# Will this change to a Trainium2 kernel pass its check?

The kernel runs 3 model parts in a row (electra, cnx2, lstm) on the 8 cores of one Trainium2 chip. It is written with Tile and Bass and kept as a source tree under src/, which a build step joins into one file. The check builds it, runs it in the instruction-level simulator with the race detector on, and compares the outputs with a reference. The source before the change passes.

## The change

~~~diff
--- a/src/cnx2/config.py
+++ b/src/cnx2/config.py
@@ -5,5 +5,6 @@
 MAIN, HALO, TAPS = 48, 3, 7
 WINDOW = MAIN + 2 * HALO
 EPS = 1e-6
+HALVES = (slice(0, 3), slice(3, 6))
 WIDTHS = (WINDOW, MAIN)
 
--- a/src/cnx2/conv.py
+++ b/src/cnx2/conv.py
@@ -1,17 +1,24 @@
-from src.common.kit import F32, P
+from src.common.kit import BF, F32, P
 from src.common.norms import row_norm
 from src.common.turns import turn
-from src.cnx2.config import DIM, EPS, KD, MAIN, TAPS
-from src.common.kit import BF
-def run(kit, work, psum, ex, b):
-    nc = kit.nc
-    taken, diag, out = kit.tile(f"taken{b}"), kit.tile(f"diag{b}"), kit.tile(f"h_out{b}")
-    ps = psum.tile([P, 1024], F32, name="conv_ps", tag="two")
-    for a in range(KD):
-        for j in range(TAPS):
-            nc.tensor.matmul(ps[0:MAIN, a * P : (a + 1) * P], lhsT=taken[a][:, j : j + MAIN], rhs=diag[:, a, j, :], start=j == 0, stop=j == TAPS - 1)
+from src.cnx2.config import DIM, EPS, HALVES, KD, MAIN, TAPS
+class Conv:
+    def __init__(self, kit, psum, b):
+        self.kit, self.b = kit, b
+        self.ps = psum.tile([P, 1024], F32, name="conv_ps", tag="two")
+    def run(self, half):
+        taken, diag = self.kit.tile(f"taken{self.b}"), self.kit.tile(f"diag{self.b}")
+        for a in range(half.start, half.stop):
+            for j in range(TAPS):
+                out = self.ps[0:MAIN, a * P : (a + 1) * P]
+                self.kit.nc.tensor.matmul(out, lhsT=taken[a][:, j : j + MAIN], rhs=diag[:, a, j, :], start=j == 0, stop=j == TAPS - 1)
+def send(kit, work, psum, ex, b, conv):
+    nc, out = kit.nc, kit.tile(f"h_out{b}")
     h = work.tile([MAIN, DIM], BF, name="c_h")
-    row_norm(kit, work, h[:], ps[0:MAIN, 0:DIM], kit.tile(f"c_g_a{b}")[:], kit.tile(f"c_b_a{b}")[:], EPS, DIM // 2)
-    nc.vector.tensor_copy(out[:], turn(kit, psum, h[:], KD))
-    ex.gather((kit.h_in[:], out[:], "R p a t -> S p R a t"))
+    row_norm(kit, work, h[:], conv.ps[0:MAIN, 0:DIM], kit.tile(f"c_g_a{b}")[:], kit.tile(f"c_b_a{b}")[:], EPS, DIM // 2)
+    for i, half in enumerate(HALVES):
+        ps = turn(kit, psum, h[:, half.start * P : half.stop * P], KD // 2)
+        copy = nc.scalar.copy if i else nc.vector.tensor_copy
+        copy(out[:, half, :], ps)
+        ex.gather((kit.h_in[:, :, half, :], out[:, half, :], "R p a t -> S p R a t"))
 
--- a/src/cnx2/down.py
+++ b/src/cnx2/down.py
@@ -1,6 +1,6 @@
 from src.common.kit import ALU, F32, P
 from src.cnx2 import grn
-from src.cnx2.config import HALO, KD, KH, MAIN, ROWS, WIDTHS, WINDOW
+from src.cnx2.config import HALO, HALVES, KD, KH, MAIN, ROWS, WIDTHS, WINDOW
 def product(kit, psum, b, hid, a, tag):
     ps = psum.tile([P, 512], F32, name=f"c_down_{tag}", tag=tag)
     for k in range(KH):
@@ -12,7 +12,7 @@
     out = kit.tile(f"y_out{b}")
     kit.nc.gpsimd.memset(out[:, 0, :, 0:HALO], 0.0)
     kit.nc.gpsimd.memset(out[:, 7, :, WINDOW - HALO :], 0.0)
-def partial(kit, work, psum, ex, b):
+def partial(kit, work, psum, ex, b, meanwhile=None):
     nc, plain, out = kit.nc, kit.plain, kit.tile(f"y_out{b}")
     lo = (WIDTHS[b] - MAIN) // 2
     size = grn.sizes(kit, work, b)
@@ -22,28 +22,33 @@
         nc.scalar.copy(plain[:, a, :], product(kit, psum, b, kit.tile(f"hid{b}"), a, "one"))
         if a == 1:
             grn.send(kit, psum, ex, b, size)
-    for a in range(KD):
-        ps = product(kit, psum, b, kit.tile(f"scaled{b}"), a, "one")
-        if a == 0:
-            inverse = grn.inverse(kit, work, psum, b)
-        by_core = lambda x: x.rearrange("p (s t) -> p s t", t=MAIN)
-        nc.vector.scalar_tensor_tensor(out[:, :, a, lo : lo + MAIN], by_core(ps), inverse[:], by_core(plain[:, a, :]), ALU.mult, ALU.add)
-    if lo:
-        nc.scalar.copy(out[:, 1:8, :, 0:lo], out[:, 0:7, :, MAIN : MAIN + lo])
-        nc.vector.tensor_copy(out[:, 0:7, :, lo + MAIN :], out[:, 1:8, :, lo : 2 * lo])
-    ex.scatter((landing(kit, b), out[:], "R p S a t -> S p R a t"))
+            if meanwhile:
+                meanwhile()
+    by_core = lambda x: x.rearrange("p (s t) -> p s t", t=MAIN)
+    for half in HALVES:
+        for a in range(half.start, half.stop):
+            ps = product(kit, psum, b, kit.tile(f"scaled{b}"), a, "one")
+            if a == 0:
+                inverse = grn.inverse(kit, work, psum, b)
+            nc.vector.scalar_tensor_tensor(out[:, :, a, lo : lo + MAIN], by_core(ps), inverse[:], by_core(plain[:, a, :]), ALU.mult, ALU.add)
+        if lo:
+            nc.scalar.copy(out[:, 1:8, half, 0:lo], out[:, 0:7, half, MAIN : MAIN + lo])
+            nc.vector.tensor_copy(out[:, 0:7, half, lo + MAIN :], out[:, 1:8, half, lo : 2 * lo])
+        ex.scatter((landing(kit, b)[:, :, half, :], out[:, :, half, :], "R p S a t -> S p R a t"))
 def reduce(kit, psum, b):
     nc, width = kit.nc, WIDTHS[b]
-    parts, xb, low = landing(kit, b), kit.tile(f"xb{b}"), kit.tile(f"u{b + 1}")
-    ps = psum.tile([P, 512], F32, name="sum_ps", tag="small")
-    total = ps[:, 0 : KD * width].rearrange("p (a t) -> p a t", a=KD)
-    for r in range(8):
-        nc.tensor.matmul(total, lhsT=kit.ident[:], rhs=parts[:, r, :, :], start=r == 0, stop=r == 7)
+    parts, xb, low, totals = landing(kit, b), kit.tile(f"xb{b}"), kit.tile(f"u{b + 1}"), []
     kit.t[f"taken{b + 1}"] = [low[:, a, :] for a in range(KD)]
+    for half in HALVES:
+        ps = psum.tile([P, 512], F32, name="sum_ps", tag="one")
+        total = ps[:, 0 : KD // 2 * width].rearrange("p (a t) -> p a t", t=width)
+        for r in range(8):
+            nc.tensor.matmul(total, lhsT=kit.ident[:], rhs=parts[:, r, half, :], start=r == 0, stop=r == 7)
+        totals += [total[:, i, :] for i in range(KD // 2)]
+        for a in range(half.start, half.stop):
+            nc.vector.scalar_tensor_tensor(low[:, a, :], totals[a], kit.c_col(f"ls{b}", a), xb[:, a, :], ALU.mult, ALU.add)
+        yield half, totals
+def keep_full(kit, b, totals):
     for a in range(KD):
-        nc.vector.scalar_tensor_tensor(low[:, a, :], total[:, a, :], kit.c_col(f"ls{b}", a), xb[:, a, :], ALU.mult, ALU.add)
-    return total
-def keep_full(kit, b, total):
-    for a in range(KD):
-        kit.nc.vector.scalar_tensor_tensor(kit.x1_full[:, a, :], total[:, a, :], kit.c_col(f"ls{b}", a), kit.tile(f"xb{b}")[:, a, :], ALU.mult, ALU.add)
+        kit.nc.vector.scalar_tensor_tensor(kit.x1_full[:, a, :], totals[a], kit.c_col(f"ls{b}", a), kit.tile(f"xb{b}")[:, a, :], ALU.mult, ALU.add)
 
--- a/src/cnx2/out.py
+++ b/src/cnx2/out.py
@@ -1,12 +1,14 @@
 from src.common.kit import BF, P
-from src.cnx2.config import DIM, KD, MAIN
-def run(kit, psum, ex):
+from src.cnx2.config import DIM, HALVES, KD, MAIN
+def turned(kit, ex, half):
+    ex.gather((kit.y1T_in[:, :, half, :], kit.u2[:, half, :], "R p a t -> S p R a t"))
+def rows(kit, psum, ex):
     nc = kit.nc
-    ex.gather((kit.y1T_in[:], kit.u2[:], "R p a t -> S p R a t"))
     ps = psum.tile([P, 1024], BF, name="turn_ps", tag="one")
     for a in range(KD):
         nc.tensor.transpose(ps[0:MAIN, a * P : (a + 1) * P], kit.u2[:, a, :], kit.ident[:])
     nc.vector.tensor_copy(kit.y1[:], ps[0:MAIN, 0:DIM])
     ex.gather((kit.y1_d, kit.y1[:], "R p d -> S (R p) d"))
-    nc.sync.dma_start(out=kit.outs[1], in_=kit.y1_d)
+def store(kit):
+    kit.store(kit.outs[1], kit.y1_d)
 
--- a/src/cnx2/up.py
+++ b/src/cnx2/up.py
@@ -1,13 +1,14 @@
 from src.common.kit import ACT, ALU, BF, F32, P
-from src.cnx2.config import KD, KH, MAIN, ROWS
+from src.cnx2.config import HALVES, KD, KH, MAIN, ROWS
 def run(kit, work, psum, b):
     nc, w, hid, squares = kit.nc, kit.tile(f"c_w_up{b}"), kit.tile(f"hid{b}"), kit.tile(f"squares{b}")
-    for m in range(KH):
-        ps = psum.tile([P, 512], F32, name="c_up_ps", tag="one")
-        for k in range(KD):
-            nc.tensor.matmul(
-                ps[:, 0:ROWS].rearrange("p (r t) -> p r t", t=MAIN), lhsT=w[:, k, m * P : (m + 1) * P], rhs=kit.h_in[:, :, k, :], start=k == 0, stop=k == KD - 1
-            )
+    banks = [psum.tile([P, 512], F32, name="c_up_ps", tag="one") for _ in range(KH)]
+    for half in HALVES:
+        for m, ps in enumerate(banks):
+            out = ps[:, 0:ROWS].rearrange("p (r t) -> p r t", t=MAIN)
+            for k in range(half.start, half.stop):
+                nc.tensor.matmul(out, lhsT=w[:, k, m * P : (m + 1) * P], rhs=kit.h_in[:, :, k, :], start=k == 0, stop=k == KD - 1)
+    for m, ps in enumerate(banks):
         nc.scalar.activation(hid[:, m, :], ps[:, 0:ROWS], ACT.Gelu_apprx_tanh, bias=kit.c_col(f"b_up{b}", m), scale=1.0)
         dump = work.tile([P, ROWS], BF, name="squared")
         nc.vector.scalar_tensor_tensor(dump[:], hid[:, m, :], 1.0, hid[:, m, :], ALU.mult, ALU.mult, accum_out=squares[:, m : m + 1])
--- a/src/common/kit.py
+++ b/src/common/kit.py
@@ -5,6 +5,7 @@
 AX = mybir.AxisListType
 CORES = 8
 P = 128
+STORE = 1024
 class Kit:
     def __init__(self, tc, ins, outs):
         whole = lambda x: x[(slice(None),) * len(x.shape)]
@@ -21,6 +22,8 @@
         if self._pid is None:
             self._pid = self.nc.sync.partition_id()
         return self._pid
+    def store(self, out, src):
+        self.nc.sync.dma_start(out=out, in_=src, max_dma_last_dim=STORE)
     def tile(self, name):
         return self.t[name] if name in self.t else self.sb[name]
 def rows(start, count):
--- a/src/electra/out.py
+++ b/src/electra/out.py
@@ -3,5 +3,5 @@
     y0 = kit.y0
     ex.gather((kit.y0_d[FIRST:, :], y0[HALO : HALO + MAIN, :], "R p d -> S (R p) d"), (kit.y0_d[0:FIRST, :], y0[WINDOW:OWN, :], "R p d -> S (R p) d"))
 def store(kit):
-    kit.nc.sync.dma_start(out=kit.outs[0], in_=kit.y0_d)
+    kit.store(kit.outs[0], kit.y0_d)
 
--- a/src/lstm/gates.py
+++ b/src/lstm/gates.py
@@ -7,7 +7,7 @@
     nc, x = kit.nc, kit.y1T_in
     for t in range(GROUPS):
         out = tiles[g][:, t * FILL * BATCH : (t + 1) * FILL * BATCH]
-        for k in range(K):
+        for k in sorted(range(K), key=lambda k: k % 6 // 3):
             nc.tensor.matmul(
                 out.rearrange("p (r w) -> p r w", r=2), lhsT=gate_columns(kit.w_in[:, k, :], g, t), rhs=x[:, 2 * q : 2 * q + 2, k % 6, :],
                 start=t == 0 and k == 0, stop=False, skip_group_check=True,
--- a/src/lstm/leave.py
+++ b/src/lstm/leave.py
@@ -15,5 +15,5 @@
     nc.vector.tensor_tensor(y2[:], v[:], kit.l_norm[:, 2, :], ALU.add)
     ex.gather((landing(kit, q), y2[:], "R (g i) c -> S (R i) (g c)", dict(i=PIECE)))
 def store(kit, q):
-    kit.nc.sync.dma_start(out=kit.outs[2][q * CHUNK * BATCH : (q + 1) * CHUNK * BATCH, :], in_=landing(kit, q))
+    kit.store(kit.outs[2][q * CHUNK * BATCH : (q + 1) * CHUNK * BATCH, :], landing(kit, q))
 
--- a/src/schedule.py
+++ b/src/schedule.py
@@ -6,8 +6,9 @@
 from src.common.psum import Banks
 from src.common.stream import Stream
 from src.electra import attention, ffn, load as electra_load, mix, out as electra_out, plan as electra_plan, qkv
-from src.cnx2 import conv, down, enter, load as cnx2_load, out as cnx2_out, plan as cnx2_plan, taps, up
-from src.cnx2.config import BLOCKS, HALO, KD, MAIN, WINDOW
+from src.cnx2 import down, enter, load as cnx2_load, out as cnx2_out, plan as cnx2_plan, taps, up
+from src.cnx2.config import BLOCKS, HALO, HALVES, KD, MAIN, WINDOW
+from src.cnx2.conv import Conv, send
 from src.lstm import load as lstm_load, plan as lstm_plan, start, tables
 from src.electra.config import HEAD, OWN
 from src.lstm.config import BATCH, CHUNK, CHUNKS, DIM, TRAIL
@@ -15,7 +16,7 @@
 ENGINES = {getattr(mybir.EngineType, x) for x in ("PE", "Activation", "DVE", "Pool", "SP")}
 def run(tc, ins, outs):
     kit = Kit(tc, ins, outs)
-    ex = Exchange(kit, 34)
+    ex = Exchange(kit, 40)
     with tc.tile_pool(name="arena", bufs=1) as pool, tc.tile_pool(name="work", bufs=2) as work, tc.tile_pool(name="banks", bufs=1, space=bass.MemoryType.PSUM) as banks:
         kit.sb = Arena(pool, consts.buffers() + electra_plan.buffers() + cnx2_plan.buffers() + lstm_plan.buffers())
         psum = Banks(banks)
@@ -56,38 +57,47 @@
     taps.build(kit, 0, range(3, 6))
     ffn.down(kit, work, psum)
     stream.run(cnx2_load.rest(kit))
-    electra_out.send(kit, ex)
 def second_layer(kit, ex, work, psum, stream):
     nc = kit.nc
     psum.use(one=[0, 1, 2, 3], two=[4], small=[6])
     enter.run(kit, psum)
-    enter.residual(kit, 0, kit.taken0, 0, WINDOW, masked=True)
+    conv = Conv(kit, psum, 0)
+    for half in HALVES:
+        conv.run(half)
     for b in range(BLOCKS):
-        conv.run(kit, work, psum, ex, b)
+        send(kit, work, psum, ex, b, conv)
         if b == 0:
+            enter.residual(kit, 0, kit.taken0, 0, WINDOW, masked=True)
             taps.build(kit, 1, range(2))
             taps.build(kit, 1, range(2, 3), nc.scalar)
         else:
             tables.build(kit, work, psum)
             tables.norm_vectors(kit, psum)
-            down.keep_full(kit, 0, total)
+            down.keep_full(kit, 0, totals)
             enter.residual(kit, 1, [kit.x1_full[:, a, :] for a in range(KD)], HALO, MAIN)
             start.run(kit, psum)
         warm.spin(kit, psum, 6)
         up.run(kit, work, psum, b)
-        down.partial(kit, work, psum, ex, b)
         if b == 0:
+            stream.hold(kit.hid0[0:1, 0, 0:16])
+            stream.run(lstm_load.feed_forward(kit))
+        down.partial(kit, work, psum, ex, b, meanwhile=None if b else lambda: electra_out.send(kit, ex))
+        if b == 0:
+            electra_out.store(kit)
             taps.build(kit, 1, range(3, 5))
             taps.build(kit, 1, range(5, 6), nc.scalar)
+            conv = Conv(kit, psum, 1)
         warm.spin(kit, psum, 7)
-        total = down.reduce(kit, psum, b)
-        if b == 0:
-            electra_out.store(kit)
-            stream.run(lstm_load.feed_forward(kit))
-    cnx2_out.run(kit, psum, ex)
+        for half, totals in down.reduce(kit, psum, b):
+            if b == 0:
+                conv.run(half)
+            else:
+                cnx2_out.turned(kit, ex, half)
+    cnx2_out.rows(kit, psum, ex)
 def third_layer(kit, ex, work, psum, stream):
     psum.use(gates_a=[0, 1], gates_b=[2, 3], one=[4, 5, 6])
     for q in range(CHUNKS):
         stream.run(lstm_load.residual(kit, q))
+    cnx2_out.store(kit)
     Pipeline(kit, work, psum, ex).run()
 
~~~

## Review

The diff moves conv allocation, splits exchanges by HALVES and reorders src/schedule.py, the hunk at line 56 being the largest. In what order did the old second_layer run its stages, which banks did psum.use give it, and what stands before and after it?

~~~text
$ cat -n src/schedule.py | sed -n '15,94p'
15	ENGINES = {getattr(mybir.EngineType, x) for x in ("PE", "Activation", "DVE", "Pool", "SP")}
16	def run(tc, ins, outs):
17	    kit = Kit(tc, ins, outs)
18	    ex = Exchange(kit, 34)
19	    with tc.tile_pool(name="arena", bufs=1) as pool, tc.tile_pool(name="work", bufs=2) as work, tc.tile_pool(name="banks", bufs=1, space=bass.MemoryType.PSUM) as banks:
20	        kit.sb = Arena(pool, consts.buffers() + electra_plan.buffers() + cnx2_plan.buffers() + lstm_plan.buffers())
21	        psum = Banks(banks)
22	        zone.lay_out(kit, heads=HEAD, own=OWN, blocks=KD * MAIN, width=KD * WINDOW, trail=TRAIL)
23	        ex.landing("zone", "size_in0", "size_in1", "y1T_in")
24	        ex.landing(*[f"o_in{q}" for q in range(CHUNKS)], *[f"{name}{q}" for q in range(2) for name in ("hT_in", "part_in")])
25	        ex.landing_in_dram("y0_d", [640, 512], BF)
26	        ex.landing_in_dram("y1_d", [384, 768], BF)
27	        for q in range(CHUNKS - 1):
28	            ex.landing_in_dram(f"y2_d{q}", [CHUNK * BATCH, DIM], BF)
29	        with ex.open(), tc.manual_schedule(engines=ENGINES):
30	            stream = Stream(kit)
31	            first_layer(kit, ex, work, psum, stream)
32	            second_layer(kit, ex, work, psum, stream)
33	            third_layer(kit, ex, work, psum, stream)
34	def first_layer(kit, ex, work, psum, stream):
35	    stream.run(electra_load.first(kit))
36	    consts.build(kit)
37	    psum.use(one=[0, 1, 2, 3, 4, 5, 6])
38	    warm.spin(kit, psum, 8)
39	    columns = [electra_load.vectors(kit), cnx2_load.vectors(kit), lstm_load.vectors(kit)]
40	    for c in columns:
41	        stream.run(c.loads("act"))
42	    stream.run(electra_load.own_rows(kit) + electra_load.rest(kit) + lstm_load.back(kit))
43	    qkv.run(kit, psum)
44	    psum.use(two=[0, 2], mix=[4], low=[6], high=[7])
45	    attention.run(kit, work, psum)
46	    psum.use(one=[0, 1, 2, 3, 4, 5, 6])
47	    mix.send(kit, ex)
48	    stream.hold(kit.mix_in[0:1, 0, 0:16])
49	    stream.run(cnx2_load.first(kit) + lstm_load.small(kit) + lstm_load.drive(kit))
50	    for c in columns[1:]:
51	        c.turn(psum)
52	    taps.build(kit, 0, range(3))
53	    warm.spin(kit, psum, 6)
54	    mix.run(kit, work, psum)
55	    ffn.up(kit, psum)
56	    taps.build(kit, 0, range(3, 6))
57	    ffn.down(kit, work, psum)
58	    stream.run(cnx2_load.rest(kit))
59	    electra_out.send(kit, ex)
60	def second_layer(kit, ex, work, psum, stream):
61	    nc = kit.nc
62	    psum.use(one=[0, 1, 2, 3], two=[4], small=[6])
63	    enter.run(kit, psum)
64	    enter.residual(kit, 0, kit.taken0, 0, WINDOW, masked=True)
65	    for b in range(BLOCKS):
66	        conv.run(kit, work, psum, ex, b)
67	        if b == 0:
68	            taps.build(kit, 1, range(2))
69	            taps.build(kit, 1, range(2, 3), nc.scalar)
70	        else:
71	            tables.build(kit, work, psum)
72	            tables.norm_vectors(kit, psum)
73	            down.keep_full(kit, 0, total)
74	            enter.residual(kit, 1, [kit.x1_full[:, a, :] for a in range(KD)], HALO, MAIN)
75	            start.run(kit, psum)
76	        warm.spin(kit, psum, 6)
77	        up.run(kit, work, psum, b)
78	        down.partial(kit, work, psum, ex, b)
79	        if b == 0:
80	            taps.build(kit, 1, range(3, 5))
81	            taps.build(kit, 1, range(5, 6), nc.scalar)
82	        warm.spin(kit, psum, 7)
83	        total = down.reduce(kit, psum, b)
84	        if b == 0:
85	            electra_out.store(kit)
86	            stream.run(lstm_load.feed_forward(kit))
87	    cnx2_out.run(kit, psum, ex)
88	def third_layer(kit, ex, work, psum, stream):
89	    psum.use(gates_a=[0, 1], gates_b=[2, 3], one=[4, 5, 6])
90	    for q in range(CHUNKS):
91	        stream.run(lstm_load.residual(kit, q))
92	    Pipeline(kit, work, psum, ex).run()
~~~

The old second_layer used psum.use with one=[0,1,2,3], two=[4], small=[6] at src/schedule.py line 62, and keep_full at line 73 reads the total after tables.build and tables.norm_vectors. The diff moves the sum tiles from tag small to tag one. Which lines in src/ take PSUM tiles, under which tag, and where is Banks?

~~~text
$ grep -rnE 'psum\.tile\(|turn\(kit|class Banks|psum\.use\(|banks\.tile|^KH|^HID|KD, KH|KD =' src
src/electra/mix.py:8:    ps = psum.tile([P, 512], F32, name="o_ps", tag="one")
src/electra/config.py:3:KD = DIM // 128
src/electra/config.py:4:KH = HID // 128
src/electra/plan.py:3:from src.electra.config import DIM, HEAD, HID, KD, KH, OWN, ROWS, SPREAD, TILES
src/electra/attention.py:11:        ps = self.ps[i] = self.psum.tile([P, 1024], F32, name="score_ps", tag="two")
src/electra/attention.py:25:        self.turned[i] = turn(kit, self.psum, p[:, 0 : SPLIT * P], SPLIT, tag="low"), turn(kit, self.psum, p[:, SPLIT * P :], TILES - SPLIT, tag="high")
src/electra/attention.py:35:        mix = self.psum.tile([P, 1024], F32, name="mix_ps", tag="mix")
src/electra/ffn.py:4:from src.electra.config import DIM, EPS, KD, KH, OWN
src/electra/ffn.py:7:    nc.vector.tensor_copy(kit.x1T[:], turn(kit, psum, kit.x1[:], KD))
src/electra/ffn.py:9:        ps = psum.tile([P, 512], F32, name="up_ps", tag="one")
src/electra/ffn.py:15:    ps = psum.tile([P, 512], F32, name="down_ps", tag="one")
src/electra/qkv.py:7:        ps = turn(kit, psum, kit.tile(f"x_sb{i}")[:], KD)
src/electra/qkv.py:13:        ps = psum.tile([P, 512], F32, name="qk_ps", tag="one")
src/electra/qkv.py:20:    ps = psum.tile([P, 512], F32, name="v_ps", tag="low")
src/cnx2/down.py:3:from src.cnx2.config import HALO, KD, KH, MAIN, ROWS, WIDTHS, WINDOW
src/cnx2/down.py:5:    ps = psum.tile([P, 512], F32, name=f"c_down_{tag}", tag=tag)
src/cnx2/down.py:38:    ps = psum.tile([P, 512], F32, name="sum_ps", tag="small")
src/cnx2/grn.py:13:    ps = psum.tile([P, 512], F32, name="size_ps", tag="small")
src/cnx2/grn.py:19:    ps = psum.tile([P, 512], F32, name="size_ps", tag="small")
src/cnx2/config.py:4:KD, KH = DIM // 128, HID // 128
src/cnx2/plan.py:3:from src.cnx2.config import BLOCKS, DIM, HID, KD, KH, MAIN, ROWS, TAPS, WIDTHS, WINDOW
src/cnx2/conv.py:9:    ps = psum.tile([P, 1024], F32, name="conv_ps", tag="two")
src/cnx2/conv.py:15:    nc.vector.tensor_copy(out[:], turn(kit, psum, h[:], KD))
src/cnx2/enter.py:6:    ps = turn(kit, psum, kit.y0[0:WINDOW, :], 4)
src/cnx2/up.py:2:from src.cnx2.config import KD, KH, MAIN, ROWS
src/cnx2/up.py:6:        ps = psum.tile([P, 512], F32, name="c_up_ps", tag="one")
src/cnx2/out.py:6:    ps = psum.tile([P, 1024], BF, name="turn_ps", tag="one")
src/schedule.py:37:    psum.use(one=[0, 1, 2, 3, 4, 5, 6])
src/schedule.py:44:    psum.use(two=[0, 2], mix=[4], low=[6], high=[7])
src/schedule.py:46:    psum.use(one=[0, 1, 2, 3, 4, 5, 6])
src/schedule.py:62:    psum.use(one=[0, 1, 2, 3], two=[4], small=[6])
src/schedule.py:89:    psum.use(gates_a=[0, 1], gates_b=[2, 3], one=[4, 5, 6])
src/common/warm.py:3:    bank = psum.tile([P, 512], F32, name="idle_bank", tag="idle")
src/common/psum.py:4:class Banks:
src/common/columns.py:25:        ps = psum.tile([P, 1024], BF, name="cols_ps", tag="one")
src/common/turns.py:2:def turn(kit, psum, src, count, width=P, tag="one", size=1024):
src/common/turns.py:4:    ps = psum.tile([P, size], BF, name="turn_ps", tag=tag)
src/lstm/gates.py:5:    return [psum.tile([P, 512], F32, name=tag, tag=tag) for tag in TAGS]
src/lstm/norm.py:9:    ps = psum.tile([P, 512], F32, name="n_ps", tag="one")
src/lstm/norm.py:14:    ps = psum.tile([P, 512], F32, name="n_ps", tag="one")
(50 lines in all)
~~~

The grep listed 40 of 50 lines: Banks is at src/common/psum.py line 4, up.py line 6 takes tag one, turns.py line 2 defaults to tag one, and size_ps at grn.py lines 13 and 19 takes small; lines past the fortieth were not shown. How does Banks rotate a tag's banks, and does a tile keep its bank until its last use or only until the rotation comes round?

~~~text
$ cat -n src/common/psum.py | sed -n '1,40p'
1	from concourse import mybir
2	BANK = 2048
3	IDLE = 7
4	class Banks:
5	    def __init__(self, pool):
6	        self.pool, self.rings, self.turn = pool, {}, {}
7	    def use(self, **rings):
8	        self.rings = {"idle": [IDLE]} | rings
9	        self.turn = dict.fromkeys(self.rings, 0)
10	    def tile(self, shape, dtype, name, tag):
11	        ring = self.rings[tag]
12	        first = ring[self.turn[tag] % len(ring)]
13	        self.turn[tag] += 1
14	        size = mybir.dt.size(dtype)
15	        assert shape[1] * size % BANK == 0
16	        return self.pool.tile(shape, dtype, name=name, offset=first * BANK)
~~~

Banks.tile takes the next bank of its ring by offset and keeps no record of live tiles (psum.py lines 10-16), so the fourth later tag-one tile reuses a bank. Hazard: keep_full reads totals after send and the tables functions named in src/schedule.py lines 71-73. How many PSUM tiles, of which tag, do tables.build and tables.norm_vectors take?

~~~text
$ cat -n src/lstm/tables.py | sed -n '1,40p'
1	from src.common.kit import ALU, AX, BF, F32, P
2	from src.lstm.config import CELLS, PIECE
3	def build(kit, work, psum):
4	    nc = kit.nc
5	    same = work.tile([P, PIECE], F32, name="same_row")
6	    nc.vector.tensor_reduce(same[:], kit.ident[:].rearrange("p (r i) -> p i r", i=PIECE), axis=AX.X, op=ALU.add)
7	    nc.vector.tensor_scalar(kit.mean8[:].rearrange("p (r i) -> p r i", i=PIECE), same[:].unsqueeze(1).to_broadcast([P, 8, PIECE]), 0.125, None, ALU.mult)
8	    nc.vector.memset(kit.spread[:], 0.0)
9	    nc.vector.tensor_copy(kit.spread[:, 112:128], same[:])
10	    ps = psum.tile([P, 1024], BF, name="turn_ps", tag="one")
11	    summed, core = work.tile([P, 8], F32, name="core_sum"), work.tile([P, 8], BF, name="same_core")
12	    nc.vector.tensor_reduce(summed[:], kit.ident[:].rearrange("p (r i) -> p r i", i=PIECE), axis=AX.X, op=ALU.add)
13	    nc.vector.tensor_copy(core[:], summed[:])
14	    nc.tensor.transpose(ps[0:8, 0:P], core[:], kit.ident[:])
15	    nc.vector.tensor_copy(kit.pick8[:], ps[0:8, 0:P])
16	def norm_vectors(kit, psum):
17	    for i in range(3):
18	        ps = psum.tile([P, 512], F32, name="norm8_ps", tag="one")
19	        kit.nc.tensor.matmul(ps[:, 0:CELLS], lhsT=kit.pick8[:], rhs=kit.norm8[:, i, :], start=True, stop=True)
20	        kit.nc.vector.tensor_copy(kit.l_norm[:, i, :], ps[:, 0:CELLS])
21	def columns_of(kit, r):
22	    return kit.spread[:, 112 - PIECE * r : 240 - PIECE * r]
~~~

The grep showed that turn in src/common/turns.py line 2 defaults to tag one, and the diff calls it once per half in send, ahead of keep_full. Does each turn call take exactly one PSUM tile from the ring, and is its width or shape affected by a count of KD // 2?

~~~text
$ cat -n src/common/turns.py | sed -n '1,30p'
1	from src.common.kit import BF, P
2	def turn(kit, psum, src, count, width=P, tag="one", size=1024):
3	    n = src.shape[0]
4	    ps = psum.tile([P, size], BF, name="turn_ps", tag=tag)
5	    for i in range(count):
6	        kit.nc.tensor.transpose(ps[0:width, i * n : (i + 1) * n], src[:, i * width : (i + 1) * width], kit.ident[0:n, 0:n])
7	    return ps[0:width, 0 : count * n].rearrange("p (c n) -> p c n", c=count)
~~~

tables.build takes one tag-one tile (tables.py line 10), norm_vectors three (line 18) and each turn call one (turns.py line 4), so more than four follow the sums before keep_full. What does the Tile library do when a pool tile is placed at an offset that a live tile holds: wait, release, or refuse?

~~~text
$ grep -rnE '[Oo]verlap|[Ss]tale|evict|released|offset=|use.after|no longer' docs
(library or docs, not printed)
~~~

The docs grep pointed to docs/trainium-docs/programming-models/02-tile.md lines 29 to 48, where hand-placed tiles are said to be allowed to overlap, with waits added for a tile's first write. What is said of a read of the older tile that comes after the newer tile was written on its bytes?

~~~text
$ cat -n docs/trainium-docs/programming-models/02-tile.md | sed -n '26,75p'
(library or docs, not printed)
~~~

02-tile.md line 48 shows that a tile's first write waits for the last use of earlier tiles on its bytes, so a late read of totals becomes a wait and not a stale read. Whether engines keep program order under manual_schedule (src/schedule.py line 29) decides if that wait closes a cycle. Where does the library set this?

~~~text
$ grep -rnE 'manual_schedule|Deadlock detected' docs/trainium-docs/programming-models/02-tile.md
(library or docs, not printed)
~~~

02-tile.md lines 184 and 206 show that engines listed in manual_schedule keep the written order inside its region, and that a needed slot which nothing but a later instruction of the same engine frees ends in a deadlock stop. Still open is an earlier refusal by the exchange calls that the diff splits. Where are Exchange's count, gather, scatter and landing checks, and what are DIM and HID behind KH?

~~~text
$ grep -rnE 'class Exchange|def (gather|scatter|landing|_send|open|hold|spin)\b|assert |^DIM, HID|HID =|HID,.*=|max_dma_last_dim' src
src/electra/config.py:1:ROWS, DIM, HID, HEAD = 640, 512, 2048, 64
src/cnx2/down.py:9:def landing(kit, b):
src/cnx2/config.py:1:ROWS, DIM, HID = 384, 768, 384
src/cnx2/config.py:2:ALL_HID = 3072
src/common/warm.py:2:def spin(kit, psum, count, cols=512):
src/common/arena.py:33:    assert top <= CAPACITY, f"the arena needs {top} bytes a partition, {need} at the fullest stage"
src/common/arena.py:39:        assert len(self.plan) == len(plans), "a name is planned twice"
src/common/stream.py:13:    def hold(self, sign):
src/common/psum.py:15:        assert shape[1] * size % BANK == 0
src/common/columns.py:14:        assert self.used <= P
src/common/zone.py:7:        assert at <= zone.shape[1]
src/common/exchange.py:4:class Exchange:
src/common/exchange.py:7:    def landing(self, *names):
src/common/exchange.py:13:    def open(self):
src/common/exchange.py:17:    def _send(self, parts, form):
src/common/exchange.py:22:    def gather(self, *parts):
src/common/exchange.py:24:    def scatter(self, *parts):
src/lstm/config.py:1:STEPS, BATCH, DIM, HID = 12, 32, 1536, 384
src/lstm/leave.py:4:def landing(kit, q):
src/lstm/pipeline.py:24:    def spin(self, count):
src/build.py:87:            assert isinstance(n.ctx, ast.Load) and n.lineno == n.end_lineno, f"{at}: not supported"
~~~

HID is 384 (src/cnx2/config.py line 1), so KH is 384 // 128 = 3 banks in up.run, within the four of the ring. Exchange is at src/common/exchange.py line 4. Do gather and scatter there accept half slices and a larger count, or does something refuse them before the ring cycle is reached?

~~~text
$ cat -n src/common/exchange.py | sed -n '1,50p'
1	from contextlib import contextmanager
2	from src.common.kit import CORES
3	GROUP = [list(range(CORES))]
4	class Exchange:
5	    def __init__(self, kit, sems):
6	        self.kit, self.count, self.landings, self.cc = kit, sems, [], None
7	    def landing(self, *names):
8	        self.landings += [self.kit.sb[name] for name in names]
9	    def landing_in_dram(self, name, shape, dtype):
10	        self.kit.t[name] = self.kit.nc.dram_tensor(name, shape, dtype)[:, :]
11	        self.landings.append(self.kit.t[name])
12	    @contextmanager
13	    def open(self):
14	        with self.kit.tc.collective(replica_groups=GROUP, shared_outs=[x[:] for x in self.landings], sems=self.count) as cc:
15	            self.cc, self.free = cc, list(cc.sems)
16	            yield
17	    def _send(self, parts, form):
18	        sem, total = self.free.pop(0), 0
19	        for out, src, pattern, *sizes in parts:
20	            total += self.cc.remote_dma_broadcast_einops(out, src, remote_sem=sem, sizes=sizes[0] if sizes else None, **{form: pattern})
21	        self.cc.wait_inc(sem, total, acquire=[part[0] for part in parts])
22	    def gather(self, *parts):
23	        self._send(parts, "repeat")
24	    def scatter(self, *parts):
25	        self._send(parts, "rearrange")
~~~

exchange.py lines 17 to 21 take one semaphore per call and pass slices on unchecked; the diff adds five calls (two in send, two in partial, one in turned) to at most 34, so 39 of 40. Two refusals remain open: does lib accept max_dma_last_dim on dma_start, and does it cap the sems count?

~~~text
$ grep -rnE 'max_dma_last_dim *[:=] *(int|Opt|None)|max_dma_last_dim[^,]*(%|assert|raise)|sems: int|sems *(>|<=|<) |if .*max_dma_last_dim|range\(sems\)' lib/concourse
(library or docs, not printed)
~~~

The grep showed max_dma_last_dim as a keyword in library signatures, and in tile.py line 2042 a test that sems is at most NUM_COLLECTIVE_SEM_LANES. A count of 40 over that limit might be refused ahead of the ring cycle. What is the value of NUM_COLLECTIVE_SEM_LANES?

~~~text
$ grep -rnE 'NUM_COLLECTIVE_SEM_LANES|^MAX_DMA_LAST_DIM' lib/concourse
(library or docs, not printed)
~~~

The lines did not show the value of NUM_COLLECTIVE_SEM_LANES, so the cap on 40 semaphores stays open. The lines read do show a cycle: tables.build's tile takes the bank of the first block-0 sum, which keep_full reads later on the vector engine. Does the check stop the build with a deadlock?

## Verdict

1. The diff moves sum_ps from tag small to tag one (down.py line 38), with one tile per half, and splits send's turn into two. Block 0's sums are still read by keep_full after tables.build and norm_vectors (schedule.py lines 71-73).
2. Before, tag small had its own bank 6 (schedule.py line 62), and tables' tag-one tiles never touched it. Now the four banks of tag one rotate with no liveness record (psum.py lines 10-16).
3. With the first sum at turn p, the second is p+1, send's two turn tiles are p+2 and p+3 (turns.py line 4), and tables.build's turn_ps (tables.py line 10) is p+4: the first sum's bank.
4. The transpose at tables.py line 14 must wait for the bank's last use, keep_full on nc.vector (02-tile.md line 48). The vector copy at tables.py line 15 waits for that transpose and is written ahead of keep_full. The engines listed keep written order (02-tile.md line 184; schedule.py lines 15, 29), so the cycle closes. This risk weighs most and fires.
5. up.run's three banks (384 // 128) fit the ring of four: closed.
6. Exchange: at most 34 old calls plus five is 39 of 40 (exchange.py line 18): closed for the pop. Whether 40 exceeds NUM_COLLECTIVE_SEM_LANES, and any limit on max_dma_last_dim's value, stay open and weigh less. The move of electra_out.send and the waits of the split exchanges were not traced and also stay open.

Forecast: deadlock.

## The check

~~~text
tile_stack_electra_cnx2_lstm.py: 44 modules, 1139 lines
E   concourse.bass_interp.DeadlockException: Deadlock detected!
E   Tile x_cols0_1441 (needed by I-3547, InstRemoteWaitInc from src/common/stream.py:10) is waiting for a slot of tag 'offset=86688 bytes=384 bufs=1 align_bytes=32' of pool 'arena' (bufs=1); live tiles on the bytes of that tag's free slots: plain_975.
E   Tile turn_ps_1202 (needed by I-1207, InstMatmult from src/lstm/tables.py:14) is waiting for a slot of tag 'offset=4096 bytes=2048 bufs=1 align_bytes=32' of pool 'banks' (bufs=1); all of that tag's slots are held by sum_ps_1102.
E   If the tiles on a line above must be live at the same time, raise bufs= for their tag or give some of them another tag.
E   If tiles on the same bytes must be live at the same time, give one of them other bytes, for example with offset= or a larger ring window.
Core 0 deadlocked waiting for tile slot x_cols0_1441 (space=SB, bytes=49152, tag=Some("offset=86688 bytes=384 bufs=1 align_bytes=32_arena_95")) in I-3547
Core 0 deadlocked waiting for tile slot turn_ps_1202 (space=PSUM, bytes=262144, tag=Some("offset=4096 bytes=2048 bufs=1 align_bytes=32_banks_101")) in I-1207
(cores stuck: [0]; every core's waits and its program are in check.log)
1 failed
~~~

## Finding the cause

The output names two waits: turn_ps of tables.py line 14 held by sum_ps, which is the traced cycle, and x_cols0 of stream.py line 10 held by plain. Whether the second is a cycle of its own or sits behind the first is open. Where in src/ are x_cols, plain and x1_full planned, written and read?

~~~text
$ grep -rnE 'x_cols|plain\b|x1_full' src
src/cnx2/down.py:16:    nc, plain, out = kit.nc, kit.plain, kit.tile(f"y_out{b}")
src/cnx2/down.py:22:        nc.scalar.copy(plain[:, a, :], product(kit, psum, b, kit.tile(f"hid{b}"), a, "one"))
src/cnx2/down.py:33:            nc.vector.scalar_tensor_tensor(out[:, :, a, lo : lo + MAIN], by_core(ps), inverse[:], by_core(plain[:, a, :]), ALU.mult, ALU.add)
src/cnx2/down.py:53:        kit.nc.vector.scalar_tensor_tensor(kit.x1_full[:, a, :], totals[a], kit.c_col(f"ls{b}", a), kit.tile(f"xb{b}")[:, a, :], ALU.mult, ALU.add)
src/cnx2/plan.py:10:        Buffer("x1_full", [P, KD, WINDOW], F32, "down0", "conv1"),
src/cnx2/plan.py:13:        Buffer("plain", [P, KD, ROWS], F32, "up0", "down1"),
src/schedule.py:77:            enter.residual(kit, 1, [kit.x1_full[:, a, :] for a in range(KD)], HALO, MAIN)
src/lstm/project.py:14:    nc.vector.tensor_tensor(out[:], ps[:, 0:CELLS], kit.tile(f"x_cols{q}")[:], ALU.add)
src/lstm/plan.py:28:            Buffer(f"x_cols{q}", [P, CELLS], BF, "drive", "tail"),
src/lstm/load.py:39:    return [("sp", kit.tile(f"x_cols{q}"), [(kit.tile(f"x_cols{q}")[:], src)])]
~~~

The grep showed plain planned from up0 to down1 (cnx2/plan.py line 13), x1_full from down0 to conv1 (line 10), and x_cols loaded on queue sp at lstm/load.py line 39. Which loader function owns line 39, and so does that load come after block 1's last read of plain?

~~~text
$ cat -n src/lstm/load.py | sed -n '18,50p'
18	    one = w.rearrange("(r p t) n -> t p r n", r=8, t=GROUPS)
19	    two = w.rearrange("(j h p t) n -> h t p j n", j=4, h=2, t=GROUPS)
20	    return [(dst[low, 0:8, :], one[0]), (dst[high, 0:8, :], one[1]), (dst[low, 8:K, :], two[0, 2]), (dst[high, 8:K, :], two[1, 2])]
21	def gate_matrix(kit, name, arrange):
22	    w, dst, parts = kit.ins[f"lstm_{name}"], kit.tile(name), []
23	    for gate in range(4):
24	        parts += arrange(dst[:, :, gate * CELLS : (gate + 1) * CELLS], w[:, mine(kit, gate)])
25	    return [("sp", dst, parts)]
26	def drive(kit):
27	    return gate_matrix(kit, "w_in", lambda dst, w: [(dst, w.rearrange("(k p) n -> p k n", p=P))])
28	def back(kit):
29	    return gate_matrix(kit, "w_back", by_state)
30	def feed_forward(kit):
31	    ins = kit.ins
32	    out = [("sp", kit.l_w_o, by_state(kit.l_w_o[:], ins["lstm_w_o"]))]
33	    one = ins["lstm_w_mup"].rearrange("(r c) n -> c r n", c=CELLS)
34	    two = one[P:CELLS, :, :].rearrange("p (j h) n -> h p j n", h=2)
35	    out.append(("sp", kit.w_mup, [(kit.w_mup[:, 0:8, :], one[0:P]), (kit.w_mup[0:GROUP, 8:K, :], two[0]), (kit.w_mup[GROUP:P, 8:K, :], two[1])]))
36	    return out + [("sp", kit.w_mdown, [(kit.w_mdown[:], ins["lstm_w_mdown"].rearrange("(k p) n -> p k n", p=P))])]
37	def residual(kit, q):
38	    src = kit.y1_d[q * P : (q + 1) * P, :].rearrange("p (r c) -> p r c", c=CELLS)[:, rows(kit.pid % 4, 1), :]
39	    return [("sp", kit.tile(f"x_cols{q}"), [(kit.tile(f"x_cols{q}")[:], src)])]
~~~

Line 39 of lstm/load.py belongs to residual, which src/schedule.py runs in third_layer, after block 1's code. So its wait on plain follows block 1. What does check.log list as standing at a wait?

~~~text
$ grep -rnE 'I-1207\b|I-3547\b|plain_975|sum_ps_1102|turn_ps_1202|wait(s|ing) (for|on)' check.log
5:Core 0, ins I-1209, InstTensorCopy from src/lstm/tables.py:15 deadlocked waiting for instruction I-1207, InstMatmult from src/lstm/tables.py:14 to complete in instruction I-1209
6:Core 0, ins I-1211, InstMatmult from src/lstm/tables.py:19 deadlocked waiting for instruction I-1209, InstTensorCopy from src/lstm/tables.py:15 to complete in instruction I-1211
7:Core 0, ins I-1211, InstMatmult from src/lstm/tables.py:19 deadlocked waiting for instruction I-1207, InstMatmult from src/lstm/tables.py:14 to start in instruction I-1211
8:Core 0, ins I-1213, InstTensorCopy from src/lstm/tables.py:20 deadlocked waiting for instruction I-1211, InstMatmult from src/lstm/tables.py:19 to complete in instruction I-1213
9:Core 0, ins I-1213, InstTensorCopy from src/lstm/tables.py:20 deadlocked waiting for instruction I-1209, InstTensorCopy from src/lstm/tables.py:15 to start in instruction I-1213
10:Core 0, ins I-1215, InstMatmult from src/lstm/tables.py:19 deadlocked waiting for instruction I-1209, InstTensorCopy from src/lstm/tables.py:15 to complete in instruction I-1215
11:Core 0, ins I-1215, InstMatmult from src/lstm/tables.py:19 deadlocked waiting for instruction I-1211, InstMatmult from src/lstm/tables.py:19 to start in instruction I-1215
12:Core 0, ins I-1216, InstTensorCopy from src/lstm/tables.py:20 deadlocked waiting for instruction I-1215, InstMatmult from src/lstm/tables.py:19 to complete in instruction I-1216
13:Core 0, ins I-1216, InstTensorCopy from src/lstm/tables.py:20 deadlocked waiting for instruction I-1213, InstTensorCopy from src/lstm/tables.py:20 to start in instruction I-1216
14:Core 0, ins I-1218, InstMatmult from src/lstm/tables.py:19 deadlocked waiting for instruction I-1209, InstTensorCopy from src/lstm/tables.py:15 to complete in instruction I-1218
15:Core 0, ins I-1218, InstMatmult from src/lstm/tables.py:19 deadlocked waiting for instruction I-1215, InstMatmult from src/lstm/tables.py:19 to start in instruction I-1218
16:Core 0, ins I-1219, InstTensorCopy from src/lstm/tables.py:20 deadlocked waiting for instruction I-1218, InstMatmult from src/lstm/tables.py:19 to complete in instruction I-1219
17:Core 0, ins I-1219, InstTensorCopy from src/lstm/tables.py:20 deadlocked waiting for instruction I-1216, InstTensorCopy from src/lstm/tables.py:20 to start in instruction I-1219
18:Core 0, ins I-1221, InstTensorScalarPtr from src/cnx2/down.py:53 deadlocked waiting for instruction I-1219, InstTensorCopy from src/lstm/tables.py:20 to start in instruction I-1221
19:Core 0, ins I-1222, InstTensorScalarPtr from src/cnx2/down.py:53 deadlocked waiting for instruction I-1221, InstTensorScalarPtr from src/cnx2/down.py:53 to start in instruction I-1222
20:Core 0, ins I-1223, InstTensorScalarPtr from src/cnx2/down.py:53 deadlocked waiting for instruction I-1222, InstTensorScalarPtr from src/cnx2/down.py:53 to start in instruction I-1223
[cut]
~~~

check.log lines 5 to 20 show one chain: tables.py lines 15, 19 and 20 wait behind the transpose of line 14, and down.py line 53 waits for line 20 to start. Open is whether reading the sums ahead of the tables tiles removes both waits.

The message names turn_ps (matmul at tables.py line 14), waiting for the bank at offset 4096 held by sum_ps. The change moved sum_ps from tag small to tag one, with one tile per half. In the ring of four banks, the two sum tiles are followed by two turn tiles in send, and tables.build's turn_ps is the fifth: it takes the first sum's bank. That bank is freed by keep_full (down.py line 53) on the vector engine, which by check.log line 18 must follow tables.py line 20, which follows line 15, which waits for the transpose of line 14. The x_cols0 wait on plain likely hangs behind it, since block 1's partial stands after keep_full. The tag change in reduce set this off.

~~~diff
--- a/src/schedule.py
+++ b/src/schedule.py
@@ -71,9 +71,9 @@
             taps.build(kit, 1, range(2))
             taps.build(kit, 1, range(2, 3), nc.scalar)
         else:
+            down.keep_full(kit, 0, totals)
             tables.build(kit, work, psum)
             tables.norm_vectors(kit, psum)
-            down.keep_full(kit, 0, totals)
             enter.residual(kit, 1, [kit.x1_full[:, a, :] for a in range(KD)], HALO, MAIN)
             start.run(kit, psum)
         warm.spin(kit, psum, 6)
~~~

The build should get past both slot waits, since the sums are now read after send's two turn tiles and before the fifth tile of the ring. The run likely passes, with the values of x1_full unchanged. Among the open points are the semaphore order of the split exchanges and the moved electra_out.send.

~~~text
tile_stack_electra_cnx2_lstm.py: 44 modules, 1139 lines
Relative error of output 0 in the simulator: 3.222e-03
Relative error of output 1 in the simulator: 4.461e-03
Relative error of output 2 in the simulator: 5.330e-03
1 passed
~~~

The fix was run again with one part left out at a time (lines of the changed kernel):
- src/schedule.py:74: needed; without it: E   AssertionError: Releasing unallocated Tile BassTileRelease(name='I-3776', opcode='TileRelease', engine=EngineType.SP, debug=OpDebugInfo(op_name=None, tensorizer_id=None, filename='
- src/schedule.py:76: needed; without it: E   concourse.bass_interp.DeadlockException: Deadlock detected!

## Why

The change moves sum_ps in src/cnx2/down.py from tag small (bank 6) to tag one (banks 0 to 3), one tile per half. After block 0's two sums, send's two turn tiles fill the ring, so turn_ps in src/lstm/tables.py takes the first sum's bank. Its transpose (line 14) waits for that sum, which keep_full still has to read; check.log chains keep_full behind the vector copies at lines 15 and 20, and so behind that transpose. Tile's scheduler stopped the build, naming turn_ps and sum_ps. Moving keep_full ahead of tables.build passed; with the old call also left in place, the check deadlocked. No run isolates the tag move or the x_cols0 wait.

Here, keep_full after tables.build held with the sums in tag small and failed with them in tag one's ring, where keep_full before tables.build held.

Read before the verdict: src/schedule.py:15-94, src/common/psum.py:1-40, src/lstm/tables.py:1-40, src/common/turns.py:1-30, docs/trainium-docs/programming-models/02-tile.md:26-75, src/common/exchange.py:1-50.
